# Will this change to a Trainium2 kernel pass its check?

The kernel runs 3 model parts in a row (fnetb, mingru, cerebras) on the 8 cores of one Trainium2 chip. It is written with Tile and Bass and kept as a source tree under src/, which a build step joins into one file. The check builds it, runs it in the instruction-level simulator with the race detector on, and compares the outputs with a reference. The source before the change passes.

## The change

~~~diff
--- a/src/cerebras/softmax.py
+++ b/src/cerebras/softmax.py
@@ -8,7 +8,7 @@
         env.put(weights=[env.arena.take("cerebras.weights", i) for i in range(2)], new_weights={}, inverse={})
     weights = env.get("weights")[head]
     peak, fresh, total = small("peak"), small("fresh"), small("total")
-    nc.vector.reduce_max(peak[:], scores[:], axis=env.axis_x)
+    env.marks.set("scores", nc.vector.reduce_max(peak[:], scores[:], axis=env.axis_x))
     nc.vector.tensor_scalar(peak[:], peak[:], new[:], -1.0, ALU.max, ALU.mult)
     fourfold = scores[:].rearrange("p (i j) -> p j i", j=4).unsqueeze(2).broadcast_to([P, 4, 4, 32])
     nc.scalar.activation(weights[:], fourfold, ACT.Exp, bias=peak[:], accum_out=total[:])
--- a/src/common/arena.py
+++ b/src/common/arena.py
@@ -14,7 +14,7 @@
 BANK_BYTES = 2048
 BANKS = {
     "time": (0, 1), "mix": (2, 3, 4), "width": (5, 6),
-    "columns": (7, 2, 3), "rows": (0, 1), "heads": (6,), "place": (7,),
+    "columns": (7, 2, 3), "rows": (0, 1), "heads": (6,), "place": (2,),
     "turn": (0, 1), "keys": (6, 7, 0, 1),
     "up": (0, 1, 2, 3), "gate": (0, 1), "update": (2, 3),
     "other": (2, 3), "own": (4, 5),
--- a/src/common/consts.py
+++ b/src/common/consts.py
@@ -74,8 +74,9 @@
         nc, arena = self.env.nc, self.env.arena
         short = arena.take("const.place_short", parts=1)
         nc.vector.tensor_copy(short[:], self.place_row[:])
-        ps = arena.bank("place", 0, [9])
-        nc.tensor.matmul(ps[:], self.ones[:], short[:], start=True, stop=True)
-        self.place = arena.take("const.place")
-        nc.vector.tensor_copy(self.place[:], ps[:])
+        self.place_sums = arena.bank("place", 0, [9])
+        nc.tensor.matmul(self.place_sums[:], self.ones[:], short[:], start=True, stop=True)
+    def keep_place(self):
+        self.place = self.env.arena.take("const.place")
+        self.env.nc.vector.tensor_copy(self.place[:], self.place_sums[:])
 
--- a/src/common/outputs.py
+++ b/src/common/outputs.py
@@ -1,16 +1,19 @@
 from concourse import mybir
 from src.common.env import BF16, CORES, P
 from src.common.exchange import cores
+from src.common.ordering import wait_for
 def make_box(env, index):
     box = env.nc.dram_tensor(f"box_{index}", [P, CORES, env.outs[index].shape[1]], BF16)
     env.put(**{f"box_{index}": box})
     return box[:, :, :]
-def store_tokens(env, index, y):
+def store_tokens(env, index, y, mark=None):
     nc, box = env.nc, env.get(f"box_{index}")
     rows = env.outs[index].rearrange("(r p) d -> p r d", p=P)
     for _, rank in cores(env.tc, mybir.EngineType.SP):
         if rank == 0:
-            nc.sync.dma_start(out=rows[:, 0, :], in_=y)
+            first = nc.sync.dma_start(out=rows[:, 0, :], in_=y)
+            if mark:
+                wait_for(env, first.ins, env.marks[mark], "the queues are kept free until then")
             nc.sync.dma_start(out=rows[:, 1:, :], in_=box[:, 1:, :])
 def store_columns(env, index, y, box):
     nc = env.nc
--- a/src/schedule.py
+++ b/src/schedule.py
@@ -69,12 +69,13 @@
     ("m.load", mingru_loads.load_up_and_down),
     ("c.load", values_in(5, 9)),
     ("f.norm_b", norm_b),
+    ("m.place", lambda env: env.consts.keep_place()),
     ("warm", warm(8, 1)),
     ("m.norm_a", mingru_norm_a),
     ("m.scans", scans_and_ends),
     ("m.side", side_branch),
     ("m.weigh", weigh_scans),
-    ("c.keys", keys_turned(2, "aaaaaa")),
+    ("c.keys", keys_turned(2, "aaaaaaaa")),
     ("c.bias", cerebras_loads.pick_biases),
     ("warm", warm(10, 1)),
     ("m.start", start_states),
@@ -84,7 +85,8 @@
     ("m.finish", finish_scans),
     ("m.out", out_proj),
     ("hold", hold("m.theirs")),
-    ("m.norm_m", lambda env: mingru_norm_m(env, keys_turned(8, "aaaa"))),
+    ("c.keys", keys_turned(10, "aa")),
+    ("m.norm_m", lambda env: mingru_norm_m(env, keys_turned(12, "aaaa"))),
     ("c.load", keys_in(8, 12)),
     ("c.load", values_in(0, 5)),
     ("c.load", values_in(9, 11)),
@@ -92,16 +94,14 @@
     ("c.clear", clear_spread),
     ("m.down", mingru_down),
     ("c.clear", cerebras_norms.clear_slots),
-    ("c.keys", keys_turned(12, "aaaaaa")),
+    ("c.keys", keys_turned(16, "aaaaa")),
     ("c.hand_over", hand_over),
-    ("c.keys", keys_turned(18, "dadada")),
+    ("c.keys", keys_turned(21, "dad")),
     ("warm", warm(24)),
     ("c.norm_a", cerebras_norms.norm_a),
     ("hold", hold("x")),
     ("c.load", values_in(11, 12)),
     ("c.load", cerebras_loads.load_out),
-    ("f.store", lambda env: store_tokens(env, 0, env.get("y0")[:])),
-    ("m.store", lambda env: store_tokens(env, 1, env.get("y1")[:])),
     ("c.load", cerebras_loads.load_up),
     ("c.query", query_and_key),
     ("c.query", spread_query),
@@ -110,6 +110,8 @@
     ("c.scores", lambda env: scores(env, 0)),
     ("c.scores", lambda env: scores(env, 1)),
     ("c.softmax", lambda env: softmax(env, 0)),
+    ("f.store", lambda env: store_tokens(env, 0, env.get("y0")[:], "scores")),
+    ("m.store", lambda env: store_tokens(env, 1, env.get("y1")[:])),
     ("c.value", value),
     ("c.softmax", lambda env: softmax(env, 1)),
     ("c.weights", lambda env: spread_weights(env, 0)),
~~~

## Review

The diff moves the bank of "place" from 7 to 2 in src/common/arena.py and splits its copy into keep_place. This look starts from that hunk: which other names use bank 2, and how does arena.bank place a tile?

~~~text
$ cat -n src/common/arena.py | sed -n '1,75p'
1	from math import prod
2	from concourse import bass
3	from src.common.env import BF16, F32, P
4	ZONES = {
5	    "const": (0, 8192),
6	    "key": (8192, 49152),
7	    "val": (57344, 49152),
8	    "wa": (106496, 36864),
9	    "wb": (143360, 36864),
10	    "act": (180224, 30720),
11	    "zero": (210944, 384),
12	}
13	SIZE = {BF16: 2, F32: 4}
14	BANK_BYTES = 2048
15	BANKS = {
16	    "time": (0, 1), "mix": (2, 3, 4), "width": (5, 6),
17	    "columns": (7, 2, 3), "rows": (0, 1), "heads": (6,), "place": (7,),
18	    "turn": (0, 1), "keys": (6, 7, 0, 1),
19	    "up": (0, 1, 2, 3), "gate": (0, 1), "update": (2, 3),
20	    "other": (2, 3), "own": (4, 5),
21	    "query": (0, 1), "key": (4, 5), "new": (6, 7), "scores": (2, 3), "value": (0, 1), "weights": (4, 5),
22	    "attended": (0, 1), "mixed": (6, 7), "out": (0,), "down": (4, 5, 6), "sum": (0,), "bias": (7,), "warm": (7, 1),
23	}
24	class Arena:
25	    def __init__(self, tc, stack, plans):
26	        self.sbuf = stack.enter_context(tc.tile_pool(name="arena", bufs=1))
27	        self.psum = stack.enter_context(tc.tile_pool(name="banks", bufs=1, space=bass.MemoryType.PSUM))
28	        self.small_pool = stack.enter_context(tc.tile_pool(name="small", bufs=2))
29	        self.plan = {f"{layer}.{name}": spec for layer, plan in plans.items() for name, spec in plan.items()}
30	        for name, (zone, at, shape, dtype, *copies) in self.plan.items():
31	            need = prod(shape) * SIZE[dtype] * (copies[0] if copies else 1)
32	            assert at % 32 == 0 and at + need <= ZONES[zone][1], f"{name} does not fit in zone {zone}: {at} + {need}"
33	        self.serial = 0
34	    def label(self, name):
35	        self.serial += 1
36	        return f"{name.replace('.', '_')}_{self.serial}"
37	    def take(self, name, copy=0, parts=P):
38	        zone, at, shape, dtype, *copies = self.plan[name]
39	        assert copy < (copies[0] if copies else 1)
40	        offset = ZONES[zone][0] + at + copy * prod(shape) * SIZE[dtype]
41	        label = self.label(name)
42	        return self.sbuf.tile([parts, *shape], dtype, name=label, tag=label, offset=offset)
43	    def take_all(self, name):
44	        return [self.take(name, i) for i in range(self.plan[name][4])]
45	    def bank(self, purpose, turn=0, shape=(512,), dtype=F32, parts=P):
46	        assert prod(shape) * SIZE[dtype] <= BANK_BYTES
47	        label = self.label(f"ps_{purpose}")
48	        bank = BANKS[purpose][turn % len(BANKS[purpose])]
49	        return self.psum.tile([parts, *shape], dtype, name=label, tag=label, offset=bank * BANK_BYTES)
50	    def small(self, tag, shape, dtype=F32, parts=P):
51	        return self.small_pool.tile([parts, *shape], dtype, name=tag, tag=tag)
~~~

Line 48 takes bank BANKS[purpose][turn modulo length] and line 49 makes the tile at a fixed offset, with the fresh label of line 47 as name and tag. Bank 2 also lies in mix, columns, up, update, other and scores on lines 16 to 21. From the schedule hunks of the diff: what runs between the place matmul and keep_place?

~~~text
$ cat -n src/schedule.py | sed -n '36,115p'
36	    return lambda env: load_values(env, range(first, last))
37	def hold(mark):
38	    return lambda env: env.stream.hold(mark)
39	def table(function):
40	    return lambda env: load_table(env, function)
41	def warm(products, turn=0):
42	    return lambda env: warm_up(env, products, turn)
43	STAGES = (
44	    ("f.load", fnetb_loads.load_transform),
45	    ("short", lambda env: env.stream.shorten()),
46	    ("f.load", fnetb_loads.load_up),
47	    ("f.load", fnetb_loads.load_down),
48	    ("m.load", mingru_loads.load_gates),
49	    ("warm", warm(36)),
50	    ("f.turn", turn_time),
51	    ("f.mix_time", mix_time),
52	    ("f.mix_width", mix_width),
53	    ("c.load", keys_in(0, 2)),
54	    ("m.load", mingru_loads.load_side_and_out),
55	    ("c.load", keys_in(2, 4)),
56	    ("m.load", mingru_loads.load_gate),
57	    ("c.load", keys_in(4, 7)),
58	    ("f.columns", lambda env: spread_columns(env, 0)),
59	    ("f.columns", lambda env: spread_columns(env, 1)),
60	    ("f.norm_a", fnetb_norm_a),
61	    ("table", table(ACT.Gelu_apprx_tanh)),
62	    ("f.up", fnetb_up),
63	    ("f.down", fnetb_down),
64	    ("f.rows", fnetb_loads.spread_rows),
65	    ("m.place", lambda env: env.consts.spread_place()),
66	    ("table", table(ACT.Silu)),
67	    ("c.keys", keys_turned(0, "aa")),
68	    ("f.columns", lambda env: spread_columns(env, 2)),
69	    ("m.load", mingru_loads.load_up_and_down),
70	    ("c.load", values_in(5, 9)),
71	    ("f.norm_b", norm_b),
72	    ("warm", warm(8, 1)),
73	    ("m.norm_a", mingru_norm_a),
74	    ("m.scans", scans_and_ends),
75	    ("m.side", side_branch),
76	    ("m.weigh", weigh_scans),
77	    ("c.keys", keys_turned(2, "aaaaaa")),
78	    ("c.bias", cerebras_loads.pick_biases),
79	    ("warm", warm(10, 1)),
80	    ("m.start", start_states),
81	    ("c.load", keys_in(7, 8)),
82	    ("c.load", cerebras_loads.load_q),
83	    ("c.load", cerebras_loads.load_kv),
84	    ("m.finish", finish_scans),
85	    ("m.out", out_proj),
86	    ("hold", hold("m.theirs")),
87	    ("m.norm_m", lambda env: mingru_norm_m(env, keys_turned(8, "aaaa"))),
88	    ("c.load", keys_in(8, 12)),
89	    ("c.load", values_in(0, 5)),
90	    ("c.load", values_in(9, 11)),
91	    ("m.gate_up", gate_up),
92	    ("c.clear", clear_spread),
93	    ("m.down", mingru_down),
94	    ("c.clear", cerebras_norms.clear_slots),
95	    ("c.keys", keys_turned(12, "aaaaaa")),
96	    ("c.hand_over", hand_over),
97	    ("c.keys", keys_turned(18, "dadada")),
98	    ("warm", warm(24)),
99	    ("c.norm_a", cerebras_norms.norm_a),
100	    ("hold", hold("x")),
101	    ("c.load", values_in(11, 12)),
102	    ("c.load", cerebras_loads.load_out),
103	    ("f.store", lambda env: store_tokens(env, 0, env.get("y0")[:])),
104	    ("m.store", lambda env: store_tokens(env, 1, env.get("y1")[:])),
105	    ("c.load", cerebras_loads.load_up),
106	    ("c.query", query_and_key),
107	    ("c.query", spread_query),
108	    ("c.new", new_scores),
109	    ("table", table(ACT.Exp)),
110	    ("c.scores", lambda env: scores(env, 0)),
111	    ("c.scores", lambda env: scores(env, 1)),
112	    ("c.softmax", lambda env: softmax(env, 0)),
113	    ("c.value", value),
114	    ("c.softmax", lambda env: softmax(env, 1)),
115	    ("c.weights", lambda env: spread_weights(env, 0)),
~~~

Lines 65 to 72 place keys_turned(0, "aa"), spread_columns(env, 2), two loads and norm_b between spread_place and the new keep_place. This look follows from arena.bank: which purpose and turn does each caller pass, and does one of those steps take bank 2 while place_sums still waits to be copied?

~~~text
$ grep -rnE '\.bank\(|def spread_columns|def norm_b|def keys_turned|spread_place|\.place\b|place_short|const\.place|def wait_for|marks|def stage_order|STAGES' src
src/schedule.py:33:def keys_turned(first, engines):
src/schedule.py:43:STAGES = (
src/schedule.py:65:    ("m.place", lambda env: env.consts.spread_place()),
src/schedule.py:136:        for name, stage in STAGES:
src/common/halves.py:11:            ps = env.arena.bank("other", c)
src/common/halves.py:21:        env.marks.set(mark, nc.gpsimd.tensor_copy(spot[:], theirs[:, 0:1]))
src/common/halves.py:24:        ps = env.arena.bank("own", c)[:, :CHUNK]
src/common/stream.py:14:        self.holder = self.env.marks[mark]
src/common/tables.py:5:    ps = env.arena.bank("warm", turn, [192])
src/common/consts.py:17:    "place_short": ("const", 7552, [9], BF16),
src/common/consts.py:68:        self.place_row = env.arena.take("const.place_row", parts=1)
src/common/consts.py:73:    def spread_place(self):
src/common/consts.py:75:        short = arena.take("const.place_short", parts=1)
src/common/consts.py:77:        ps = arena.bank("place", 0, [9])
src/common/consts.py:79:        self.place = arena.take("const.place")
src/common/consts.py:80:        nc.vector.tensor_copy(self.place[:], ps[:])
src/common/vectors.py:38:def spread_columns(env, part):
src/common/vectors.py:41:    sums = env.arena.bank("columns", part, [count(COLUMNS[first:last])])
src/common/vectors.py:56:    turned = env.arena.bank("heads", 0, [2, 3], dtype=BF16)
src/common/vectors.py:64:        ps = env.arena.bank(purpose, turn, [step])
src/common/turns.py:5:    turned = env.arena.bank(purpose, turn, [len(blocks), rows], BF16)
src/common/turns.py:12:    turned = [env.arena.bank("turn", i, [(blocks + 1) // 2, P], BF16) for i in range(2)]
src/common/env.py:14:        self.marks = Marks()
src/common/pipeline.py:13:    return [env.arena.bank(purpose, i, shape) for i in range(len(BANKS[purpose]))]
src/common/ordering.py:3:def wait_for(env, later, earlier, why):
src/fnetb/norm_b.py:6:def norm_b(env):
src/fnetb/norm_b.py:10:    env.marks.set("f.sums", add_halves(env, own, theirs, total))
src/fnetb/transform.py:15:    sums = [env.arena.bank("mix", j, [2, 256]) for j in range(3)]
src/fnetb/transform.py:27:    outs = [env.arena.bank("width", c) for c in range(2)]
src/mingru/chain.py:18:    nc, take, place = env.nc, env.arena.take, env.consts.place
src/mingru/chain.py:33:    nc, small, place = env.nc, env.arena.small, env.consts.place
src/mingru/chain.py:38:    env.marks.set("ends", nc.vector.tensor_tensor(a[:], product, before, ALU.mult))
src/mingru/recurrence.py:8:    ps = env.arena.bank(purpose, c, [slots.stop - slots.start, P])
src/mingru/out_proj.py:13:    env.marks.set("m.sums", add_halves(env, own, theirs, x1))
src/cerebras/down.py:11:            ps = env.arena.bank("down", c)
src/cerebras/mix.py:10:    ps = env.arena.bank("attended", head, [P])
src/cerebras/finish.py:6:    ps = env.arena.bank("sum", 0, [COLS])
src/cerebras/scores.py:16:    ps = env.arena.bank("scores", head, [P])
src/cerebras/scores.py:30:        ps = env.arena.bank("new", head, [P])
src/cerebras/out_proj.py:11:        ps = env.arena.bank("out", 0, [COLS])
(45 lines in all)
~~~

The grep shows spread_columns(env, 2) passing part as turn at src/common/vectors.py:41, so turn 2 picks the third entry of columns, bank 3. It also shows "other", which begins at bank 2, at src/common/halves.py:11, and norm_b calling add_halves. This look asks: which function takes "other", and does add_halves take bank 2?

~~~text
$ cat -n src/common/halves.py | sed -n '1,45p'
1	from src.common.env import ACT, ALU, P
2	CHUNK = 384
3	WIDTH = 2 * CHUNK
4	OWN, OTHER = 0, 1
5	def half_sums(env, mine, theirs, part, rest=None, mark=None):
6	    nc = env.nc
7	    mine, theirs = env.arena.take(mine), env.arena.take(theirs)
8	    cols = [slice(c * CHUNK, (c + 1) * CHUNK) for c in range(2)]
9	    with env.exchange.open(theirs[:]) as port:
10	        for c in range(2):
11	            ps = env.arena.bank("other", c)
12	            part(ps[:, :CHUNK], OTHER, cols[c])
13	            if c:
14	                nc.scalar.activation(mine[:, cols[c]], ps[:, :CHUNK], ACT.Copy)
15	            else:
16	                nc.vector.tensor_copy(mine[:, cols[c]], ps[:, :CHUNK])
17	        port.go(port.swap(mine[:]))
18	        port.receive(16)
19	    if mark:
20	        spot = env.arena.small("spot", [1])
21	        env.marks.set(mark, nc.gpsimd.tensor_copy(spot[:], theirs[:, 0:1]))
22	    own = []
23	    for c in range(2):
24	        ps = env.arena.bank("own", c)[:, :CHUNK]
25	        part(ps, OWN, cols[c])
26	        if rest:
27	            rest(ps, cols[c])
28	        own.append(ps)
29	    return own, theirs
30	def add_halves(env, own, theirs, out):
31	    added = []
32	    for c, ps in enumerate(own):
33	        cols = slice(c * CHUNK, (c + 1) * CHUNK)
34	        added.append(env.nc.vector.tensor_tensor(out[:, cols], ps, theirs[:, cols], ALU.add))
35	    return added[0]
~~~

The earlier grep lists banks by purpose and two calls of add_halves (norm_b.py:10, mingru/out_proj.py:13), but not every caller of the helpers. This look asks: which stages call the halves helpers, the helpers of pipeline.py, turn helpers and the wait helpers by name?

~~~text
$ grep -rnE 'add_halves|send_halves|halves import|pipeline import|turns import|wait_for|hold\(|keys_turned|turn_next|cache import' src
src/main.py:8:from src.common.pipeline import Counters
src/schedule.py:6:from src.cerebras.cache import load_keys, load_values, turn_keys
src/schedule.py:33:def keys_turned(first, engines):
src/schedule.py:37:def hold(mark):
src/schedule.py:38:    return lambda env: env.stream.hold(mark)
src/schedule.py:67:    ("c.keys", keys_turned(0, "aa")),
src/schedule.py:77:    ("c.keys", keys_turned(2, "aaaaaa")),
src/schedule.py:86:    ("hold", hold("m.theirs")),
src/schedule.py:87:    ("m.norm_m", lambda env: mingru_norm_m(env, keys_turned(8, "aaaa"))),
src/schedule.py:95:    ("c.keys", keys_turned(12, "aaaaaa")),
src/schedule.py:97:    ("c.keys", keys_turned(18, "dadada")),
src/schedule.py:100:    ("hold", hold("x")),
src/schedule.py:126:    ("hold", hold("x2")),
src/common/halves.py:30:def add_halves(env, own, theirs, out):
src/common/stream.py:2:from src.common.ordering import wait_for
src/common/stream.py:13:    def hold(self, mark):
src/common/stream.py:23:            wait_for(self.env, section, self.holder, "the stream is held")
src/common/norms.py:2:from src.common.turns import turn_out
src/common/ordering.py:3:def wait_for(env, later, earlier, why):
src/fnetb/down.py:1:from src.common.halves import OWN, half_sums
src/fnetb/norm_a.py:2:from src.common.halves import OTHER, OWN
src/fnetb/norm_a.py:4:from src.common.turns import turn_out
src/fnetb/up.py:2:from src.common.halves import OTHER, OWN
src/fnetb/up.py:3:from src.common.pipeline import activated, uses
src/fnetb/norm_b.py:2:from src.common.halves import add_halves
src/fnetb/norm_b.py:10:    env.marks.set("f.sums", add_halves(env, own, theirs, total))
src/fnetb/transform.py:3:from src.common.turns import turn_blocks
src/mingru/norm_m.py:2:from src.common.halves import OTHER, OWN
src/mingru/down.py:1:from src.common.halves import half_sums
src/mingru/chain.py:3:from src.common.halves import OTHER, OWN
src/mingru/norm_a.py:2:from src.common.halves import OTHER, OWN
src/mingru/recurrence.py:2:from src.common.halves import OTHER, OWN
src/mingru/finish.py:2:from src.common.halves import add_halves
src/mingru/finish.py:7:    add_halves(env, own, x1, x1)
src/mingru/out_proj.py:1:from src.common.halves import CHUNK, add_halves, half_sums
src/mingru/out_proj.py:13:    env.marks.set("m.sums", add_halves(env, own, theirs, x1))
src/mingru/gate_up.py:2:from src.common.halves import OTHER, OWN
src/mingru/gate_up.py:3:from src.common.pipeline import gated, uses
src/cerebras/mix.py:2:from src.cerebras.cache import QUADS
src/cerebras/mix.py:5:from src.common.pipeline import products, uses
(45 lines in all)
~~~

In halves.py half_sums takes "other" at line 11 and copies it out at lines 14 and 16, and add_halves takes no bank. The second grep names src/cerebras/cache.py for turn_keys, which the changed c.keys stages call. This look asks: what do load_keys, load_values and turn_keys address, and with which copies?

~~~text
$ grep -rnE '.*' src/cerebras/cache.py
1:from concourse import bass
2:from src.common.env import ACT, P
3:from src.common.turns import turn_blocks
4:QUADS = 4
5:FULL = 8
6:KEY_CHUNKS = (8, 4)
7:RAW = [("raw_key", 0), ("raw_key", 1), ("raw_key", 2), ("raw_key", 3), ("raw_val", 0), ("raw_val", 1), ("raw_val", 2),
8:       ("raw_key", 0), ("raw_wa", 0), ("raw_wa", 1), ("raw_wa", 2), ("raw_wa", 3)]
9:def one_head(env, source, shared):
10:    parity = env.consts.parity(env.nc.sync)
11:    if shared:
12:        return source[bass.ds(parity * 64, 64), 1:2, :, :].rearrange("n o t e -> (n o) t e")
13:    return source[:, bass.ds(parity * 2, 1), :, :].rearrange("n o t e -> (n o) t e")
14:def load_values(env, chunks):
15:    n = 4 * QUADS
16:    for chunk in chunks:
17:        tile = env.arena.take("cerebras.values", chunk)
18:        env.live.setdefault("values", {})[chunk] = tile
19:        shared = chunk >= FULL
20:        first = n * (chunk - FULL * shared)
21:        head = one_head(env, env.ins["cerebras_v_past"], shared)[first : first + n]
22:        rows = head.rearrange("(g s) (i j) e -> s i g (j e)", s=4, j=4)
23:        env.stream.load(tile, [(tile[s * 32 : (s + 1) * 32].rearrange("p g j e -> p g (j e)"), rows[s]) for s in range(4)])
24:def load_keys(env, chunks):
25:    for chunk in chunks:
26:        name, slot = RAW[chunk]
27:        tile = env.arena.take(f"cerebras.{name}", slot)
28:        env.live.setdefault("raw_keys", {})[chunk] = tile
29:        shared = chunk >= KEY_CHUNKS[0]
30:        head = one_head(env, env.ins["cerebras_k_past"], shared)
31:        if shared:
32:            first = 16 * (chunk - KEY_CHUNKS[0])
33:            pieces = [(tile[h * 64 : (h + 1) * 64], head[:, h * 64 + first : h * 64 + first + 16, :]) for h in range(2)]
34:        else:
35:            pieces = [(tile[:], head[:, 16 * chunk : 16 * (chunk + 1), :])]
36:        env.stream.load(tile, pieces)
37:def turn_keys(env, groups, engines):
38:    keys, raw = env.live.setdefault("keys", {}), env.get("raw_keys")
39:    for group, engine in zip(groups, engines, strict=True):
40:        chunk, half = divmod(group, 2)
(51 lines in all)
~~~

Lines 7 and 8 put key chunks 4 to 6 in raw_val, chunk 7 again in raw_key slot 0 and chunks 8 to 11 in raw_wa; line 40 gives two groups per chunk. This look, from the same function, asks: which bank does each group take, and where does the turned key land?

~~~text
$ cat -n src/cerebras/cache.py | sed -n '37,51p'
37	def turn_keys(env, groups, engines):
38	    keys, raw = env.live.setdefault("keys", {}), env.get("raw_keys")
39	    for group, engine in zip(groups, engines, strict=True):
40	        chunk, half = divmod(group, 2)
41	        head = int(chunk >= KEY_CHUNKS[0])
42	        if head not in keys:
43	            keys[head] = env.arena.take(("cerebras.keys_full", "cerebras.keys_shared")[head])
44	        turned = turn_blocks(env, "keys", group, [raw[chunk][:, 8 * half + t, :] for t in range(8)])
45	        first = 8 * (group - 2 * KEY_CHUNKS[0] * head)
46	        if head:
47	            out = keys[1][:].rearrange("p n (h t) -> p h n t", h=2)[:, :, :, first : first + 8]
48	            source = turned[:].rearrange("p t (h n) -> p h n t", h=2)
49	        else:
50	            out, source = keys[0][:, :, first : first + 8], turned[:].rearrange("p t n -> p n t")
51	        env.nc.vector.tensor_copy(out, source) if engine == "d" else env.nc.scalar.activation(out, source, ACT.Copy)
~~~

Line 44 passes group as turn, so groups 0 and 1 take banks 6 and 7, and none of banks 6, 7, 0 and 1 is bank 2. The diff's store hunks read y0 and y1 much later, after softmax(0). Which tiles share their bytes in zone act, and where are y0 and y1 taken?

~~~text
$ grep -rnE '\("act", |y0|"y1|\by1\b|"place"|\("const", [67]' src
src/schedule.py:103:    ("f.store", lambda env: store_tokens(env, 0, env.get("y0")[:])),
src/schedule.py:104:    ("m.store", lambda env: store_tokens(env, 1, env.get("y1")[:])),
src/common/arena.py:17:    "columns": (7, 2, 3), "rows": (0, 1), "heads": (6,), "place": (7,),
src/common/consts.py:10:    "ones": ("const", 768, [P], BF16),
src/common/consts.py:16:    "minus_half": ("const", 7520, [1], F32),
src/common/consts.py:17:    "place_short": ("const", 7552, [9], BF16),
src/common/consts.py:18:    "place": ("const", 7584, [9], F32),
src/common/consts.py:19:    "column_rows_0": ("act", 6144, [P * count(COLUMNS[: CUTS[1]])], BF16),
src/common/consts.py:20:    "column_rows_1": ("act", 18432, [P * count(COLUMNS[CUTS[1] : CUTS[2]])], BF16),
src/common/consts.py:22:    "heads": ("act", 29440, [P], BF16),
src/common/consts.py:69:        sem = env.tc.alloc_semaphore("place")
src/common/consts.py:77:        ps = arena.bank("place", 0, [9])
src/fnetb/plan.py:12:    "normed": ("act", 0, [WIDTH], BF16),
src/fnetb/plan.py:13:    "x1": ("act", 3072, [WIDTH], BF16, 2),
src/fnetb/plan.py:14:    "hidden": ("act", 6144, [HIDDEN_BLOCKS, 128], BF16, 2),
src/fnetb/plan.py:15:    "mine": ("act", 12288, [WIDTH], BF16),
src/fnetb/plan.py:16:    "theirs": ("act", 15360, [WIDTH], BF16),
src/fnetb/plan.py:17:    "sum": ("act", 18432, [WIDTH], F32),
src/fnetb/plan.py:18:    "gain": ("act", 24576, [WIDTH], BF16),
src/fnetb/plan.py:19:    "bias": ("act", 26112, [WIDTH], BF16),
src/fnetb/plan.py:20:    "y": ("act", 27648, [WIDTH], BF16),
src/fnetb/norm_b.py:15:    env.put(y0=y)
src/mingru/norm_m.py:11:        port.go(port.swap(h[OWN][:]), port.to_box(env.get("y0")[:]))
src/mingru/norm_a.py:9:        rms_columns(env, env.get("y0")[:], normed[:], outs, "mingru_g_a", EPS)
src/mingru/plan.py:17:    "products": ("const", 7648, [3, INNER_BLOCKS], F32),
src/mingru/plan.py:18:    "lasts": ("const", 7744, [3, INNER_BLOCKS], F32),
src/mingru/plan.py:19:    "ends": ("const", 7840, [2, INNER_BLOCKS], F32),
src/mingru/plan.py:20:    "all_ends": ("const", 7904, [4, 2 * INNER_BLOCKS], F32),
src/mingru/plan.py:22:    "normed": ("act", 0, [WIDTH], BF16),
src/mingru/plan.py:23:    "h": ("act", 3072, [2, WIDTH], BF16),
src/mingru/plan.py:24:    "mine": ("act", 12288, [WIDTH], BF16),
src/mingru/plan.py:25:    "theirs": ("act", 15360, [WIDTH], BF16),
src/mingru/plan.py:26:    "sum": ("act", 18432, [WIDTH], F32),
src/mingru/plan.py:27:    "normed_m": ("act", 1536, [WIDTH], BF16),
src/mingru/plan.py:28:    "h_m": ("act", 24576, [WIDTH], BF16, 2),
src/mingru/plan.py:29:    "hidden": ("act", 6144, [HIDDEN_BLOCKS, 128], BF16, 2),
src/mingru/plan.py:30:    "mine_m": ("act", 13824, [WIDTH], BF16),
src/mingru/plan.py:31:    "theirs_m": ("act", 16896, [WIDTH], BF16),
src/mingru/plan.py:32:    "y": ("act", 29184, [WIDTH], BF16),
src/mingru/finish.py:9:    env.put(y1=y)
(68 lines in all)
~~~

fnetb "y" lies at act 27648, mingru "y" at act 29184, each with 768 bf16 columns, 1536 bytes, so up to 29184 and 30720; norm_b.py:15 and finish.py:9 put them. The grep cut off before the cerebras entries. Which cerebras tiles lie in act, and do any cover those bytes?

~~~text
$ grep -rnE '\("act", |\("val", |store_tokens|nc\.sync|"weights|QUADS \*' src/cerebras
src/cerebras/plan.py:8:    "raw_val": ("val", 36864, [16, 128], BF16, 3),
src/cerebras/plan.py:10:    "values": ("val", 0, [4, 4, 128], BF16, 12),
src/cerebras/plan.py:22:    "x": ("act", 0, [HALF_WIDTH], BF16),
src/cerebras/plan.py:23:    "normed": ("act", 21504, [WIDTH], BF16),
src/cerebras/plan.py:24:    "q": ("act", 3072, [2, 128], BF16),
src/cerebras/plan.py:25:    "k": ("act", 3584, [2, 128], BF16),
src/cerebras/plan.py:26:    "v": ("act", 4096, [2, 128], F32),
src/cerebras/plan.py:27:    "scratch": ("act", 5120, [128], F32),
src/cerebras/plan.py:28:    "h": ("act", 6144, [2, BLOCKS, 128], BF16),
src/cerebras/plan.py:29:    "weights": ("act", 12288, [4, 4, 32], BF16, 2),
src/cerebras/plan.py:30:    "mix": ("act", 14336, [2, 128], BF16),
src/cerebras/plan.py:31:    "mix_turned": ("act", 14848, [COLS], BF16),
src/cerebras/plan.py:32:    "all_mix": ("act", 15360, [8, COLS], BF16),
src/cerebras/plan.py:33:    "x2": ("act", 18432, [COLS], F32),
src/cerebras/plan.py:34:    "x2_short": ("act", 19200, [COLS + STATS], BF16),
src/cerebras/plan.py:35:    "all_x2": ("act", 19616, [8, COLS + STATS], BF16),
src/cerebras/plan.py:36:    "normed_m": ("act", 22912, [WIDTH], BF16),
src/cerebras/plan.py:37:    "h_m": ("act", 6144, [BLOCKS, 128], BF16),
src/cerebras/plan.py:38:    "hidden": ("act", 9216, [HIDDEN_BLOCKS, 128], BF16),
src/cerebras/plan.py:39:    "parts": ("act", 10752, [8, COLS], BF16),
src/cerebras/plan.py:40:    "partial": ("act", 26112, [WIDTH], BF16),
src/cerebras/plan.py:41:    "y": ("act", 3456, [COLS], BF16),
src/cerebras/plan.py:42:    "box": ("act", 19584, [8, COLS], BF16),
src/cerebras/cache.py:10:    parity = env.consts.parity(env.nc.sync)
src/cerebras/loads.py:7:    full = bass.ds(env.consts.parity(env.nc.sync) * (2 * P), P)
src/cerebras/softmax.py:9:    weights = env.get("weights")[head]
src/cerebras/softmax.py:22:    weights, spread = env.get("weights")[head], env.get("spread_p")[head]
src/cerebras/softmax.py:23:    turned = env.arena.bank("weights", head, [4, P], BF16)
~~~

The cerebras act tile that starts last is partial, at 26112; its length, WIDTH, is not printed, so whether it covers bytes of y0 stays open. The diff's store now calls wait_for on first.ins and a mark. How do wait_for and Marks work, what do cores open, and what in src/common uses the sync queue?

~~~text
$ grep -rnE 'add_dep|dependency|class Marks|def (set|wait_for|cores|__|hold|load|open)|raise|assert .*(mark|set)|holder|nc\.sync|\.If\(|yield|earlier|later|EngineType|dma_start' src/common
src/common/outputs.py:11:    for _, rank in cores(env.tc, mybir.EngineType.SP):
src/common/outputs.py:13:            nc.sync.dma_start(out=rows[:, 0, :], in_=y)
src/common/outputs.py:14:            nc.sync.dma_start(out=rows[:, 1:, :], in_=box[:, 1:, :])
src/common/outputs.py:20:    for _, rank in cores(env.tc, mybir.EngineType.SP):
src/common/outputs.py:22:            nc.sync.dma_start(out=columns[:, 0, :], in_=y)
src/common/outputs.py:23:            nc.sync.dma_start(out=columns[:, 1:, :], in_=box[:, 1:, :])
src/common/arena.py:25:    def __init__(self, tc, stack, plans):
src/common/stream.py:5:    def __init__(self, env):
src/common/stream.py:10:        self.holder = None
src/common/stream.py:13:    def hold(self, mark):
src/common/stream.py:14:        self.holder = self.env.marks[mark]
src/common/stream.py:15:    def load(self, tile, pieces):
src/common/stream.py:21:                self.env.nc.sync.dma_start(out=out, in_=in_).then_inc(sem, 16)
src/common/stream.py:22:        if self.holder is not None:
src/common/stream.py:23:            wait_for(self.env, section, self.holder, "the stream is held")
src/common/stream.py:24:            self.holder = None
src/common/stream.py:33:    def __init__(self, env, name):
src/common/stream.py:36:    def __getitem__(self, k):
src/common/tables.py:1:def load_table(env, function):
src/common/consts.py:33:    def __init__(self, env):
src/common/consts.py:36:        self.numbers = {engine: engine.partition_id() for engine in (nc.sync, nc.scalar, nc.vector)}
src/common/consts.py:63:    def load_place(self):
src/common/consts.py:71:            env.nc.scalar.dma_start(out=self.x_own[:], in_=env.ins["fnetb_x"][bass.ds(number * P, P), :]).then_inc(sem, 16)
src/common/consts.py:72:            env.nc.scalar.dma_start(out=self.place_row[:], in_=table[bass.ds(number, 1), :]).then_inc(sem, 16)
src/common/vectors.py:18:def load_vectors(env, engine):
src/common/vectors.py:36:            engine.dma_start(out=out, in_=in_).then_inc(sem, 16)
src/common/env.py:10:    def __init__(self, tc, ins, outs):
src/common/exchange.py:10:def cores(tc, *engines):
src/common/exchange.py:12:        yield arm, arm.logical % CORES
src/common/exchange.py:14:    def __init__(self, env):
src/common/exchange.py:18:    def open(self, dst=None, box=None):
src/common/exchange.py:23:            yield Port(self.env, cc, dst, box)
src/common/exchange.py:25:    def __init__(self, env, cc, dst, box):
src/common/exchange.py:29:        for arm, rank in cores(self.env.tc, mybir.EngineType.Pool):
src/common/pipeline.py:5:    def __init__(self, tc):
src/common/ordering.py:3:def wait_for(env, later, earlier, why):
src/common/ordering.py:4:    env.tc.add_manual_dep(later, earlier.name, SYNC, reason=why)
src/common/ordering.py:5:class Marks:
src/common/ordering.py:6:    def __init__(self):
src/common/ordering.py:8:    def set(self, name, instruction):
(41 lines in all)
~~~

ordering.py:4 passes earlier.name to add_manual_dep, and stream.py:23 makes the same call with a section; the bodies of Marks and of cores are shown only in part, and this listing covers no sync user outside src/common. Which lines name a bank 2 purpose, and what does Marks.set keep?

~~~text
$ grep -rnE '"(mix|columns|up|update|other|scores)"|\.ins\b|def norm_b|layer_norm|def turn_out|def rms|turn_out\(|half_sums\(|self\[|self\.\w+\[name\]|for arm|tc\.(Switch|cores|per|arm|rank)|section =' src
src/common/halves.py:5:def half_sums(env, mine, theirs, part, rest=None, mark=None):
src/common/halves.py:11:            ps = env.arena.bank("other", c)
src/common/arena.py:16:    "time": (0, 1), "mix": (2, 3, 4), "width": (5, 6),
src/common/arena.py:17:    "columns": (7, 2, 3), "rows": (0, 1), "heads": (6,), "place": (7,),
src/common/arena.py:19:    "up": (0, 1, 2, 3), "gate": (0, 1), "update": (2, 3),
src/common/arena.py:20:    "other": (2, 3), "own": (4, 5),
src/common/arena.py:21:    "query": (0, 1), "key": (4, 5), "new": (6, 7), "scores": (2, 3), "value": (0, 1), "weights": (4, 5),
src/common/arena.py:38:        zone, at, shape, dtype, *copies = self.plan[name]
src/common/arena.py:44:        return [self.take(name, i) for i in range(self.plan[name][4])]
src/common/stream.py:19:            section = tc.active_crit_inst
src/common/stream.py:27:        rows = self.env.ins[source].rearrange("(p k) n -> p k n", p=P)
src/common/consts.py:71:            env.nc.scalar.dma_start(out=self.x_own[:], in_=env.ins["fnetb_x"][bass.ds(number * P, P), :]).then_inc(sem, 16)
src/common/vectors.py:19:    ins, take = env.ins, env.arena.take
src/common/vectors.py:41:    sums = env.arena.bank("columns", part, [count(COLUMNS[first:last])])
src/common/turns.py:9:def turn_out(env, row, outs, gain, bias=None):
src/common/env.py:12:        self.ins, self.outs = ins, outs
src/common/exchange.py:11:    for arm in tc.SwitchCoreId(list(engines), n=ARMS):
src/common/exchange.py:29:        for arm, rank in cores(self.env.tc, mybir.EngineType.Pool):
src/common/pipeline.py:29:    gates, updates, n = ring(env, "gate", shape), ring(env, "update", shape), len(steps)
src/common/norms.py:26:def rms_columns(env, row, normed, out, gain, eps, meanwhile=None):
src/common/norms.py:35:    turn_out(env, normed, out, gain)
src/common/ordering.py:9:        self.named[name] = getattr(instruction, "ins", instruction)
src/common/ordering.py:11:        return self.named[name]
src/fnetb/down.py:14:    env.put(fnetb_sums=half_sums(env, "fnetb.mine", "fnetb.theirs", part, rest))
src/fnetb/norm_a.py:15:        turn_out(env, normed[:], outs, "fnetb_g_a0", "fnetb_b_a0")
src/fnetb/up.py:14:    activated(env, "up", [P], steps, ACT.Gelu_apprx_tanh, tiles)
src/fnetb/loads.py:4:    take, ins, stream = env.arena.take, env.ins, env.stream
src/fnetb/norm_b.py:6:def norm_b(env):
src/fnetb/transform.py:15:    sums = [env.arena.bank("mix", j, [2, 256]) for j in range(3)]
src/mingru/down.py:8:    env.put(mingru_sums=half_sums(env, "mingru.mine_m", "mingru.theirs_m", part))
src/mingru/recurrence.py:26:        gate, update = project(env, w_f, c, here, "gate"), project(env, w_u, c, here, "update")
src/mingru/recurrence.py:38:        ps = project(env, w_y, c, slice(0, 2), "up")
src/mingru/out_proj.py:11:    own, theirs = half_sums(env, "mingru.mine", "mingru.theirs", part, rest, mark="m.theirs")
src/cerebras/plan.py:30:    "mix": ("act", 14336, [2, 128], BF16),
src/cerebras/up.py:12:    activated(env, "up", [P], steps, ACT.Gelu_apprx_tanh, tiles)
src/cerebras/cache.py:21:        head = one_head(env, env.ins["cerebras_v_past"], shared)[first : first + n]
src/cerebras/cache.py:30:        head = one_head(env, env.ins["cerebras_k_past"], shared)
src/cerebras/scores.py:16:    ps = env.arena.bank("scores", head, [P])
src/cerebras/scores.py:23:    env.live.setdefault("scores", {})[head] = ps
src/cerebras/loads.py:6:    rows = env.ins[f"cerebras_{name}"].rearrange("(p k) n -> p k n", p=P)
(45 lines in all)
~~~

Marks keeps the .ins (ordering.py:9) and cores opens SwitchCoreId arms (exchange.py:11). Bank 2 purposes are named at transform, spread_columns, half_sums, the activated and gated rings, recurrence and scores; the pattern does not show what norm_b calls. Does lib use a manual dependency, and where is reduce_max declared?

~~~text
$ grep -rnE 'def reduce_max|return self\.(tensor_reduce|reduce)|reduce_max\(|manual_dep|def SwitchCoreId' lib/concourse
(library or docs, not printed)
~~~

The last result shows that add_manual_dep is used widely in lib and that reduce_max is declared at bass_primitives_rust.pyi:585, but it shows neither its return type nor how a dependency from inside an arm is lowered. Both stay open, as does the body of norm_b.

## Verdict

1. The change copies place_sums out after norm_b instead of at once, moves its bank from 7 to 2, turns keys earlier, and stores y0 after a mark.
2. Bank, the risk that weighs most: place_sums stays live over schedule.py:67-71. cache.py:44 passes group as turn, so arena.py:18 and 48 give groups 0 and 1 banks 6 and 7; the old bank 7 would collide. spread_columns(env, 2) takes columns[2], bank 3 (vectors.py:41). add_halves takes no bank (halves.py:30-35); "other" is copied out at halves.py:14-16 in f.down, before. The rest of norm_b was not read; likely no bank 2.
3. Keys: two groups per chunk (cache.py:40). Groups 2 to 11 need chunks 1 to 5, loaded at schedule.py:53-57; groups 12 to 15 need chunks 6 and 7, the latter loaded at line 81, before the hold. Chunks 4 to 6 now leave raw_val earlier than values 9 to 11 take those bytes (cerebras/plan.py:8 and 10). keys_shared is still first taken at group 16.
4. y0 and y1 start at act 27648 and 29184; the cerebras act tile that starts last is partial, at 26112, and its length is not printed.
5. The mark is set in softmax(0), before the moved stores; Marks keeps .ins (ordering.py:9). Still open: the manual dependency inside a SwitchCoreId arm, the return of reduce_max, and the order of the sync queue; likely safe.

Forecast: passes.

## The check

~~~text
tile_stack_fnetb_mingru_cerebras.py: 50 modules, 1559 lines
Relative error of output 0 in the simulator: 3.581e-03
Relative error of output 1 in the simulator: 6.006e-03
Relative error of output 2 in the simulator: 7.166e-03
1 passed
~~~

## What the pass rests on

The check passed, with relative errors 3.581e-03, 6.006e-03 and 7.166e-03, but a pass does not show that bank 2 is what keeps place_sums whole. The choice to test is bank 7 for place, which group 1 of the keys also takes. What do the docs say of two tiles at one offset, releases and waits for a slot?

~~~text
$ grep -rnE 'tile slot|released|release.*(overlap|offset|last)|overlap.*(tile|offset)|same (offset|bytes|slot)' docs
(library or docs, not printed)
~~~

The grep pointed to docs/trainium-docs/programming-models/02-tile.md, line 48 on placing tiles by hand with waits added, and line 62 on a compile stopped as a deadlock. Which accesses make an overlapping tile's first write wait?

~~~text
$ cat -n docs/trainium-docs/programming-models/02-tile.md | sed -n '44,68p'
(library or docs, not printed)
~~~

Line 48 says that the first write of a tile placed with offset= is held until earlier-written tiles on its bytes have been used for the last time, so group 1 in bank 7 would wait for the keep_place copy. On which engine are the sums of spread_columns(env, 2), placed after the keys, copied, and does that stand ahead of keep_place?

~~~text
$ cat -n src/common/vectors.py | sed -n '36,72p'
36	            engine.dma_start(out=out, in_=in_).then_inc(sem, 16)
37	    return SimpleNamespace(where=where, heads=heads, waiting=[])
38	def spread_columns(env, part):
39	    v = env.consts.vectors
40	    first, last = CUTS[part : part + 2]
41	    sums = env.arena.bank("columns", part, [count(COLUMNS[first:last])])
42	    tile = env.arena.take(f"const.columns_{part}")
43	    v.waiting.append((tile, sums))
44	    at = 0
45	    for name, n in COLUMNS[first:last]:
46	        row, begin, size = v.where[name]
47	        for k in range(n):
48	            env.nc.tensor.matmul(sums[:, at + k : at + k + 1], row[:, begin:][:, every(n, k, 0, size)], env.consts.ones[:, :1],
49	                                 start=True, stop=True)
50	        v.where[name] = (tile, at, n)
51	        at += n
52	def keep_columns(env):
53	    tile, sums = env.consts.vectors.waiting.pop(0)
54	    env.nc.vector.tensor_copy(tile[:], sums[:])
55	def turn_heads(env):
56	    turned = env.arena.bank("heads", 0, [2, 3], dtype=BF16)
57	    env.nc.tensor.transpose(turned[:].rearrange("p v h -> p (v h)"), env.consts.vectors.heads[:], env.consts.ident[:6, :6])
58	    return turned
59	def spread_row(env, name, out, purpose, turn=0):
60	    nc = env.nc
61	    n = out.shape[1]
62	    step = 384 if n % 384 == 0 else n
63	    for first in range(0, n, step):
64	        ps = env.arena.bank(purpose, turn, [step])
65	        nc.tensor.matmul(ps[:], env.consts.ones[:], env.consts.row(name, first, step), start=True, stop=True)
66	        nc.scalar.activation(out[:, first : first + step], ps[:], ACT.Copy)
~~~

The body of norm_b was left open, and keep_place follows it. This look, from schedule.py:71, asks: which engines does norm_b use, and does it read anything that the tensor engine produces after the key turns at line 67?

~~~text
$ cat -n src/fnetb/norm_b.py | sed -n '1,20p'
1	from src.common.env import ALU
2	from src.common.halves import add_halves
3	from src.common.norms import mean_and_rstd
4	from src.common.vectors import keep_columns
5	from src.fnetb.config import CHUNK, EPS
6	def norm_b(env):
7	    nc = env.nc
8	    (own, theirs), gain, bias = env.get("fnetb_sums", "fnetb_gain", "fnetb_bias")
9	    total, y = env.arena.take("fnetb.sum"), env.arena.take("fnetb.y")
10	    env.marks.set("f.sums", add_halves(env, own, theirs, total))
11	    moments, rstd = mean_and_rstd(env, [total[:, c * CHUNK : (c + 1) * CHUNK] for c in range(2)], EPS)
12	    nc.vector.scalar_tensor_tensor(total[:], total[:], moments[:, 0:1], gain[:], ALU.subtract, ALU.mult)
13	    nc.vector.scalar_tensor_tensor(y[:], total[:], rstd[:], bias[:], ALU.mult, ALU.add)
14	    keep_columns(env)
15	    env.put(y0=y)
~~~

norm_b calls keep_columns at line 14, after its other vector instructions; it pops the oldest waiting sums (vectors.py:53) and copies them on vector at line 54, ahead of keep_place. spread_columns puts its matmuls on tensor after the keys. Do other callers pop parts 0 and 1 first, so that norm_b copies part 2?

~~~text
$ grep -rnE 'keep_columns|waiting|manual_schedule|TileContext\(' src
src/main.py:25:        stack.enter_context(tc.manual_schedule())
src/schedule.py:137:    with env.tc.manual_schedule():
src/common/vectors.py:37:    return SimpleNamespace(where=where, heads=heads, waiting=[])
src/common/vectors.py:43:    v.waiting.append((tile, sums))
src/common/vectors.py:52:def keep_columns(env):
src/common/vectors.py:53:    tile, sums = env.consts.vectors.waiting.pop(0)
src/fnetb/norm_a.py:5:from src.common.vectors import keep_columns
src/fnetb/norm_a.py:13:            keep_columns(env)
src/fnetb/norm_b.py:4:from src.common.vectors import keep_columns
src/fnetb/norm_b.py:14:    keep_columns(env)
~~~

The grep shows keep_columns called in norm_a.py:13, likely for parts 0 and 1, and in norm_b.py:14, so norm_b likely copies part 2; schedule.py:137 opens manual_schedule, likely keeping written order per engine. Does bank 7 for place, with nothing else changed, close a cycle between the tensor and vector engines?

Bank 2 keeps place_sums off the banks that the key turns and spread_columns(env, 2) take between spread_place and keep_place. In bank 7, key group 1 (schedule.py:67, cache.py:44) must wait for the last use of place_sums, the vector copy in keep_place. On vector that copy stands behind keep_columns in norm_b.py:14, which likely reads part 2 of the columns, whose matmuls (vectors.py:48) stand on tensor behind group 1. The waits close a circle, so Tile's scheduler should stop the build.

~~~diff
--- a/src/common/arena.py
+++ b/src/common/arena.py
@@ -14,7 +14,7 @@
 BANK_BYTES = 2048
 BANKS = {
     "time": (0, 1), "mix": (2, 3, 4), "width": (5, 6),
-    "columns": (7, 2, 3), "rows": (0, 1), "heads": (6,), "place": (2,),
+    "columns": (7, 2, 3), "rows": (0, 1), "heads": (6,), "place": (7,),
     "turn": (0, 1), "keys": (6, 7, 0, 1),
     "up": (0, 1, 2, 3), "gate": (0, 1), "update": (2, 3),
     "other": (2, 3), "own": (4, 5),
~~~

Likely a deadlock at the build: Tile's scheduler likely reports the tensor engine's first write of key group 1 in bank 7 waiting for the release of the place tile, and the 8 cores should never run.

~~~text
tile_stack_fnetb_mingru_cerebras.py: 50 modules, 1559 lines
E   concourse.bass_interp.DeadlockException: Deadlock detected!
E   Tile mingru_w_up_89_1234 (needed by I-5245, InstRemoteWaitInc from src/common/stream.py:18) is waiting for a slot of tag 'mingru_w_up_89' (without tag= or offset=, a tile's tag is its name) of pool 'arena' (bufs=1); live tiles on the bytes of that tag's free slots: const_column_rows_2_10_132.
E   Tile ps_keys_86_1166 (needed by I-1167, InstMatmult from src/common/turns.py:7) is waiting for a slot of tag 'ps_keys_86' (without tag= or offset=, a tile's tag is its name) of pool 'banks' (bufs=1); live tiles on the bytes of that tag's free slots: ps_place_83_1149.
E   If tiles on the same bytes must be live at the same time, give one of them other bytes, for example with offset= or a larger ring window.
Core 0 deadlocked waiting for tile slot mingru_w_up_89_1234 (space=SB, bytes=786432, tag=Some("mingru_w_up_89_arena_95")) in I-5245
Core 0 deadlocked waiting for tile slot ps_keys_86_1166 (space=PSUM, bytes=262144, tag=Some("ps_keys_86_banks_98")) in I-1167
(cores stuck: [0]; every core's waits and its program are in check.log)
1 failed
~~~

## Why

The change leaves place_sums uncopied until keep_place, after norm_b. src/common/arena.py puts it in bank 2, while key groups 0 and 1, turned in between, take banks 6 and 7, and spread_columns(env, 2) takes bank 3. That version passed. With place back in bank 7 and nothing else changed, Tile's scheduler stopped the build: ps_keys_86, the tile of group 1, waited for a slot whose bytes the live ps_place_83 held. What kept ps_place_83 live is likely keep_columns (norm_b.py:14), ahead of keep_place on vector, with its matmuls behind group 1 on tensor; the runs did not isolate that, nor the delayed stores and earlier key turns.

In this kernel, with place copied before the keys were turned, bank 7 held though key group 1 also took it; with the copy after norm_b, bank 7 failed and bank 2 held.

Read before the verdict: src/common/arena.py:1-75, src/schedule.py:36-115, src/common/halves.py:1-45, src/cerebras/cache.py:37-51.
